# Will this change to a Trainium2 kernel pass its check?

The kernel runs 3 model parts in a row (pythia1b, helium, granmoe) on the 8 cores of one Trainium2 chip. It is written with Tile and Bass and kept as a source tree under src/, which a build step joins into one file. The check builds it, runs it in the instruction-level simulator with the race detector on, and compares the outputs with a reference. The source before the change passes.

## The change

~~~diff
--- a/src/helium/body.py
+++ b/src/helium/body.py
@@ -16,6 +16,7 @@
     k.joined, k.gated = [None] * 7, [None] * 7
     k.act.preload_act_table_set("natural_log_exp_and_others")
     filled = gate_up.together(k, (0, 1, 2))
+    k.g0 = filled
     norm.root(k, 1)
     k.act.preload_act_table_set("silu_and_others")
     gate_up.scale(k, 0, filled)
@@ -26,6 +27,8 @@
             halves = [(slice(96 * n, 96 * n + 96), k.a["piece_b"][:, n, :]) for n in range(2)]
             k.pieces_b = to_rows(k, k.a["own_b"], halves, 1, ("dve", "dve"), k.folded_b)
         gate_up.scale(k, f + 2, filled if f == 0 else gate_up.single(k, f + 2))
+        if f == 1:
+            k.g3 = k.now("pe")
     gate_up.join(k, 4)
     gate_up.join(k, 5)
     gate_up.scale(k, 6, gate_up.single(k, 6))
--- a/src/schedule.py
+++ b/src/schedule.py
@@ -31,32 +31,33 @@
         exchange.all_sent(k)
     store.decoded(k)
 def layer_one(k):
-    exchange.beacon(k, "start")
-    exchange.record(k, 0)
-    k.hold(k.act, k.now("sp"))
     for sp_half, act_half in zip(load.prompt(k, 0), load.prompt(k, 1)):
         k.stream.load(k.sp, *sp_half)
         k.stream.load(k.act, *act_half)
     vectors.load_gains(k)
     vectors.load_small(k)
-    prompt.front(k)
-    exchange.beacon(k, "normed", k.normed[1])
-    exchange.record(k, 1)
-    k.stream.feed(load.projections(k) + load.up(k) + load.out(k), k.normed[1])
+    k.stream.feed(load.projections(k) + load.up(k) + load.out(k))
     vectors.load_rest(k)
     k.stream.feed(g_load.projections(k) + g_load.past(k, "k_past", "k_past"))
+    prompt.front(k)
     prompt.projections(k)
     k.stream.feed(h_load.gate(k) + h_load.up_low(k), k.k_filled)
     prompt.attention_and_up(k)
+    exchange.beacon(k, "kfilled", k.k_filled)
     k.hold(k.pool, k.softmax_done)
     project.clear(k)
     second.up_first_half(k)
+    exchange.beacon(k, "up", k.up_done)
+    k.stream.feed(h_load.up_high(k), k.up_done)
+    exchange.record(k, 0, 1)
     second.down_second_half(k)
     second.turn_keys(k)
+    exchange.beacon(k, "keys", k.keys_read)
+    exchange.record(k, 2)
     k.folded_b = [second.gather_half_b(k, lane) for lane in range(2)][-1]
     prepare.repeat_keys(k)
-    rest = h_load.up_high(k) + h_load.down(k) + g_load.past(k, "v_past", "v_stage") + g_load.output(k)
-    k.stream.feed(rest, arrival(k, "y1"), sent(k, "y1"), k.keys_read)
+    rest = h_load.down(k) + g_load.past(k, "v_past", "v_stage") + g_load.output(k)
+    k.rest = rest
     second.down_early(k, range(0, 8, 2))
     h_body.squares(k, 0)
     second.down_early(k, range(8, 16, 2))
@@ -65,6 +66,10 @@
 def layer_two(k):
     h_body.inputs(k)
     h_body.gate_and_up(k)
+    exchange.beacon(k, "g0", k.g0)
+    exchange.beacon(k, "g3", k.g3)
+    exchange.record(k, 3)
+    k.stream.feed(k.rest, arrival(k, "y1"), sent(k, "y1"), k.keys_read)
     exchange.signal(k, "gated", k.gate_up_done)
     prepare.clear_parts(k)
     h_body.down_first(k)
~~~

## Review

The diff moves the calls exchange.beacon and exchange.record in src/schedule.py and adds new beacon names such as kfilled, up, keys, g0 and g3. Where are beacon and record defined and called over src/, and where are signal, arrival, sent, hold and now defined?

~~~text
$ grep -rnE 'beacon|record\(|def (signal|arrival|sent|all_sent|hold|now|feed|load)\b|k\.rest\b|k\.g0|k\.g3|keys_read|up_done|k_filled' src
src/schedule.py:19:        section.finish("x w_v w_q w_k h_a h_m", k.up_done)
src/schedule.py:20:        section.finish("w_gate h_up_lo h_up_hi", k.gate_up_done)
src/schedule.py:34:    exchange.beacon(k, "start")
src/schedule.py:35:    exchange.record(k, 0)
src/schedule.py:43:    exchange.beacon(k, "normed", k.normed[1])
src/schedule.py:44:    exchange.record(k, 1)
src/schedule.py:49:    k.stream.feed(h_load.gate(k) + h_load.up_low(k), k.k_filled)
src/schedule.py:59:    k.stream.feed(rest, arrival(k, "y1"), sent(k, "y1"), k.keys_read)
src/schedule.py:68:    exchange.signal(k, "gated", k.gate_up_done)
src/common/kit.py:21:    def hold(self, engine, *marks):
src/common/kit.py:29:    def now(self, engine):
src/common/stream.py:7:    def load(self, queue, name, out, in_, *after):
src/common/stream.py:16:    def feed(self, loads, *after):
src/common/order.py:14:    def now(self):
src/common/order.py:63:def hold(k, engine, marks):
src/common/exchange.py:47:def all_sent(k):
src/common/exchange.py:50:    k.pool.wait_ge(k.beacon_sent, len(k.beacons))
src/common/exchange.py:53:def arrival(k, name):
src/common/exchange.py:55:def sent(k, name):
src/common/exchange.py:57:def signal(k, name, *after):
src/common/exchange.py:71:def beacon(k, name, *after):
src/common/exchange.py:72:    sems = [k.tc.alloc_semaphore(f"beacon_{name}_{r}") for r in range(CORES)]
src/common/exchange.py:73:    if not hasattr(k, "beacons"):
src/common/exchange.py:74:        k.beacons, k.beacon_sent = [], k.tc.alloc_semaphore("beacon_sent")
src/common/exchange.py:75:    k.beacons.append(sems)
src/common/exchange.py:83:        k.pool.remote_sem_update(sems[rank], k.beacon_sent, root.pnc, root.rid, mask)
src/common/exchange.py:87:def record(k, *which):
src/common/exchange.py:88:    for sems in [k.beacons[w] for w in which]:
src/pythia1b/project.py:27:    k.hold(k.dve, k.k_filled, k.biases_made)
src/pythia1b/prompt.py:32:    k.k_filled = k.done("pe", last)
src/pythia1b/second.py:12:    k.up_done = k.now("pe")
src/granmoe/prepare.py:25:    k.keys_read = k.done("pe", last)
src/granmoe/prepare.py:26:    return k.keys_read
src/granmoe/prepare.py:36:    k.hold(k.pool, k.gate_up_done)
src/granmoe/prepare.py:39:    k.hold(k.dve, k.loaded["v_stage"], k.gate_up_done)
src/build.py:158:def load(name):
src/helium/body.py:33:    k.gate_up_done = k.now("pe")
~~~

The grep put beacon and record at src/common/exchange.py lines 71 and 87, signal, arrival, sent and all_sent at lines 47 to 57, and hold and now in src/common/order.py and src/common/kit.py. What semaphores does each beacon allocate?

~~~text
$ cat -n src/common/exchange.py | sed -n '1,80p'
1	from typing import NamedTuple
2	from concourse.libnrt import PhysicalAddress
3	from concourse.replica_groups import get_dma_mask_from_physical, logical_to_physical_core_id
4	from src.common.order import Mark
5	from src.common.shapes import CORES, OWN
6	NODE_CORES, ALL_ENGINES = 128, 16
7	class Port:
8	    def __init__(self, k, name):
9	        self.arrived, self.sent = (k.tc.alloc_semaphore(f"{kind}_{name}") for kind in ("arrived", "sent"))
10	        self.total, self.own = 0, k.pool.remote_dma_broadcast_local_sem_inc
11	def _open(k, name, after):
12	    port = k.ports[name] = Port(k, name)
13	    k.hold(k.pool, *after)
14	    return port
15	def _send(k, name, out, in_, after, **pattern):
16	    port = _open(k, name, after)
17	    inst = k.pool.remote_dma_broadcast_einops(out, in_, port.arrived, port.sent, **pattern)
18	    port.total = inst.ins.remote_sem_inc()
19	class Job(NamedTuple):
20	    name: str
21	    transfers: list
22	    after: tuple
23	    from_root: bool = True
24	def to_root(k, jobs):
25	    ports = [Port(k, job.name) for job in jobs]
26	    for port, job in zip(ports, jobs):
27	        senders = range(0 if job.from_root else 1, CORES)
28	        port.total, port.own = sum(_engines(r) for r in senders) * len(job.transfers), ALL_ENGINES * len(job.transfers)
29	        k.ports[job.name] = port
30	    for arm in k.pool.switch_core_id(n=NODE_CORES):
31	        rank = arm.logical % CORES
32	        root = PhysicalAddress.from_phys(logical_to_physical_core_id(arm.logical - rank))
33	        mask = get_dma_mask_from_physical(arm.pa.phys, root.phys)
34	        assert mask.bit_count() == _engines(rank)
35	        for port, job in zip(ports, jobs):
36	            for mark in job.after:
37	                k.pool.wait_ge(mark.sem, mark.value)
38	            sent = 0
39	            if rank or job.from_root:
40	                for to, source in job.transfers:
41	                    k.pool.remote_dma(to(rank), source, port.arrived, port.sent, root.pnc, root.rid, mask)
42	                    sent += _engines(rank)
43	            if rank:
44	                k.pool.sem_inc(port.arrived, port.total)
45	            if sent < port.own:
46	                k.pool.sem_inc(port.sent, port.own - sent)
47	def all_sent(k):
48	    for name in k.ports:
49	        k.hold(k.pool, sent(k, name))
50	    k.pool.wait_ge(k.beacon_sent, len(k.beacons))
51	def _engines(rank):
52	    return ALL_ENGINES if rank < CORES // 2 else 8
53	def arrival(k, name):
54	    return Mark(k.ports[name].arrived, k.ports[name].total, None)
55	def sent(k, name):
56	    return Mark(k.ports[name].sent, k.ports[name].own, None)
57	def signal(k, name, *after):
58	    port = _open(k, name, after)
59	    inst = k.pool.remote_sem_update_broadcast(port.arrived, port.sent)
60	    port.total = inst.ins.remote_sem_inc()
61	def scatter(k, name, send, recv, *after):
62	    _send(k, name, recv, send, after, rearrange="R p S t -> S p R t")
63	def lane_of(ap, lane):
64	    return ap.rearrange("p (i j) t -> p j i t", j=2)[:, lane]
65	def both_lanes(ap):
66	    return ap.rearrange("p (i j) t -> p i (j t)", j=2)
67	def gather(k, name, mine, every, *after):
68	    _send(k, name, every, mine, after, repeat="R p f -> S p R f")
69	def row_transfer(piece, rows):
70	    return lambda rank: rows[:, rank * OWN : (rank + 1) * OWN], piece
71	def beacon(k, name, *after):
72	    sems = [k.tc.alloc_semaphore(f"beacon_{name}_{r}") for r in range(CORES)]
73	    if not hasattr(k, "beacons"):
74	        k.beacons, k.beacon_sent = [], k.tc.alloc_semaphore("beacon_sent")
75	    k.beacons.append(sems)
76	    for arm in k.pool.switch_core_id(n=NODE_CORES):
77	        rank = arm.logical % CORES
78	        root = PhysicalAddress.from_phys(logical_to_physical_core_id(arm.logical - rank))
79	        mask = get_dma_mask_from_physical(arm.pa.phys, root.phys)
80	        mask &= -mask
~~~

The first grep listed src/schedule.py as the file that holds almost every moved call, beside now and hold in src/common/order.py. What is the order of calls in src/schedule.py before the change, up to line 80, and where do all_sent and the finishing sections stand?

~~~text
$ cat -n src/schedule.py | sed -n '1,80p'
1	from src.common import consts, exchange, store, vectors
2	from src.common.exchange import arrival, row_transfer, sent
3	from src.granmoe import body as g_body
4	from src.granmoe import finish as g_finish
5	from src.granmoe import load as g_load
6	from src.granmoe import prepare
7	from src.granmoe import project
8	from src.helium import body as h_body
9	from src.helium import load as h_load
10	from src.pythia1b import load, prompt, second
11	def run(k):
12	    with k.open("constants", ends=("pool",)):
13	        consts.emit(k)
14	        prepare.constants(k)
15	    with k.open("stack") as section:
16	        layer_one(k)
17	        layer_two(k)
18	        layer_three(k)
19	        section.finish("x w_v w_q w_k h_a h_m", k.up_done)
20	        section.finish("w_gate h_up_lo h_up_hi", k.gate_up_done)
21	        store.rows_landed(k, section, "rows_b", arrival(k, "part_h1"))
22	        section.finish("rows_early", k.piece_early)
23	        section.finish("rows_h0 rows_h1", *k.pieces_h)
24	    store.prompt_b(k)
25	    for rows, out in (("rows_early", store.prompt_early), ("rows_h0", store.helium_0), ("rows_h1", store.helium_1), ("rows_late", store.prompt_late)):
26	        with k.open(rows) as section:
27	            store.rows_landed(k, section, rows)
28	        out(k)
29	    with k.open("final"):
30	        g_finish.fold(k, 1)
31	        exchange.all_sent(k)
32	    store.decoded(k)
33	def layer_one(k):
34	    exchange.beacon(k, "start")
35	    exchange.record(k, 0)
36	    k.hold(k.act, k.now("sp"))
37	    for sp_half, act_half in zip(load.prompt(k, 0), load.prompt(k, 1)):
38	        k.stream.load(k.sp, *sp_half)
39	        k.stream.load(k.act, *act_half)
40	    vectors.load_gains(k)
41	    vectors.load_small(k)
42	    prompt.front(k)
43	    exchange.beacon(k, "normed", k.normed[1])
44	    exchange.record(k, 1)
45	    k.stream.feed(load.projections(k) + load.up(k) + load.out(k), k.normed[1])
46	    vectors.load_rest(k)
47	    k.stream.feed(g_load.projections(k) + g_load.past(k, "k_past", "k_past"))
48	    prompt.projections(k)
49	    k.stream.feed(h_load.gate(k) + h_load.up_low(k), k.k_filled)
50	    prompt.attention_and_up(k)
51	    k.hold(k.pool, k.softmax_done)
52	    project.clear(k)
53	    second.up_first_half(k)
54	    second.down_second_half(k)
55	    second.turn_keys(k)
56	    k.folded_b = [second.gather_half_b(k, lane) for lane in range(2)][-1]
57	    prepare.repeat_keys(k)
58	    rest = h_load.up_high(k) + h_load.down(k) + g_load.past(k, "v_past", "v_stage") + g_load.output(k)
59	    k.stream.feed(rest, arrival(k, "y1"), sent(k, "y1"), k.keys_read)
60	    second.down_early(k, range(0, 8, 2))
61	    h_body.squares(k, 0)
62	    second.down_early(k, range(8, 16, 2))
63	    second.send_early(k)
64	    h_body.squares(k, 1)
65	def layer_two(k):
66	    h_body.inputs(k)
67	    h_body.gate_and_up(k)
68	    exchange.signal(k, "gated", k.gate_up_done)
69	    prepare.clear_parts(k)
70	    h_body.down_first(k)
71	    gated = arrival(k, "gated")
72	    jobs = [row_transfer(k.a["piece_b"][:, n, :], k.a["rows_b"][:, n]) for n in range(2)]
73	    exchange.to_root(k, [exchange.Job("rows_b", jobs, (*k.pieces_b, gated))])
74	    exchange.gather(k, "x", k.a["send_x"], k.a["recv_x"], k.shared, gated)
75	    h_body.early_rows(k)
76	    g_body.take(h_body.down_lane(k, 0))
77	    h_body.send_lane(k, 0)
78	    exchange.to_root(k, [exchange.Job("rows_early", [row_transfer(k.a["piece_early"], k.a["rows_early"])], (k.piece_early,))])
79	    prepare.sort_values(k)
80	def layer_three(k):
~~~

The lines through 80 showed that beacon allocates one semaphore per core, and line 83 in the first grep that the pool queue updates them; the rest of it was cut off at line 80. What does the remainder of beacon do with its after marks, and what does record wait on and write?

~~~text
$ cat -n src/common/exchange.py | sed -n '71,110p'
71	def beacon(k, name, *after):
72	    sems = [k.tc.alloc_semaphore(f"beacon_{name}_{r}") for r in range(CORES)]
73	    if not hasattr(k, "beacons"):
74	        k.beacons, k.beacon_sent = [], k.tc.alloc_semaphore("beacon_sent")
75	    k.beacons.append(sems)
76	    for arm in k.pool.switch_core_id(n=NODE_CORES):
77	        rank = arm.logical % CORES
78	        root = PhysicalAddress.from_phys(logical_to_physical_core_id(arm.logical - rank))
79	        mask = get_dma_mask_from_physical(arm.pa.phys, root.phys)
80	        mask &= -mask
81	        for mark in after:
82	            k.pool.wait_ge(mark.sem, mark.value)
83	        k.pool.remote_sem_update(sems[rank], k.beacon_sent, root.pnc, root.rid, mask)
84	        if rank:
85	            for r in range(CORES):
86	                k.pool.sem_inc(sems[r], 1)
87	def record(k, *which):
88	    for sems in [k.beacons[w] for w in which]:
89	        for r in (4, 0, 1, 5, 2, 6, 3, 7):
90	            k.sp.wait_ge(sems[r], 1)
91	            k.done("sp", k.sp.nop())
~~~

The first grep named src/common/order.py lines 14 and 63 as the definitions of now and hold, on which the new marks g0 and g3 and the older mark up_done rest. How is a mark made, and how is it waited upon?

~~~text
$ cat -n src/common/order.py | sed -n '1,80p'
1	from typing import NamedTuple
2	ENGINES = ("pe", "act", "dve", "pool", "sp")
3	class Mark(NamedTuple):
4	    sem: object
5	    value: int
6	    section: str | None
7	class Count:
8	    def __init__(self, k, name, step=1):
9	        self.k, self.sem, self.step, self.value = k, k.tc.alloc_semaphore(name), step, 0
10	    def mark(self, inst):
11	        inst.then_inc(self.sem, self.step)
12	        self.value += self.step
13	        return self.now()
14	    def now(self):
15	        return Mark(self.sem, self.value, self.k.section.name)
16	class Bank:
17	    def __init__(self, number):
18	        self.number, self.free = number, ()
19	class Section:
20	    def __init__(self, k, name, ends):
21	        self.k, self.name, self.ends, self.finished = k, name, ends, {}
22	    def finish(self, names, *marks):
23	        for name in names.split():
24	            self.finished[name] = marks
25	    def __enter__(self):
26	        k = self.k
27	        assert k.section is None
28	        k.section, k.seen = self, {}
29	        for count in k.all_counts():
30	            count.value = 0
31	        for bank in k.banks:
32	            bank.free = ()
33	        k.a.touched.clear()
34	        k.loaded.clear()
35	        self.done = {}
36	        k.tc.no_sync_barrier()
37	        self.critical = k.tc.tile_critical(name=self.name, done=self.done)
38	        self.critical.__enter__()
39	        return self
40	    def __exit__(self, kind, value, trace):
41	        k = self.k
42	        if kind is None:
43	            self.list_done()
44	        k.section = None
45	        stop = self.critical.__exit__(kind, value, trace)
46	        if kind is None:
47	            k.tc.no_sync_barrier()
48	        return stop
49	    def list_done(self):
50	        k = self.k
51	        ends = [k.counts[name].now() for name in self.ends if k.counts[name].value]
52	        lists = {(m.sem, m.value): [] for marks in self.finished.values() for m in marks}
53	        free = {f"bank{b.number}": b.free for b in k.banks}
54	        for name in sorted(k.a.touched):
55	            marks = self.finished.get(name) or free.get(name) or ends
56	            for mark in marks:
57	                assert mark.section == self.name, f"{name}: finished at a mark of section {mark.section}"
58	                lists.setdefault((mark.sem, mark.value), []).append(k.a.whole(name))
59	        for c in k.all_counts():
60	            if c.value:
61	                lists.setdefault((c.sem, c.value), [])
62	        self.done.update(lists)
63	def hold(k, engine, marks):
64	    for mark in marks:
65	        if mark is None:
66	            continue
67	        assert mark.section in (None, k.section.name), f"a mark of section {mark.section} is waited for in {k.section.name}"
68	        key = (id(engine), id(mark.sem))
69	        if k.seen.get(key, 0) < mark.value:
70	            engine.wait_ge(mark.sem, mark.value)
71	            k.seen[key] = mark.value
~~~

The first grep named src/common/stream.py lines 7 and 16 as load and feed, and the change moves h_load.up_high and the remaining loads to other feeds. Which queues does feed use, and on which engine does it place the wait for its after marks?

~~~text
$ cat -n src/common/stream.py | sed -n '1,60p'
1	from src.common.order import Count
2	SLOTS = 8
3	class Stream:
4	    def __init__(self, k):
5	        self.k, self.next = k, 0
6	        self.slots = [Count(k, f"stream_{n}", step=16) for n in range(SLOTS)]
7	    def load(self, queue, name, out, in_, *after):
8	        k, slot = self.k, self.slots[self.next % SLOTS]
9	        self.next += 1
10	        k.hold(queue, *after)
11	        if slot.value:
12	            k.hold(queue, slot.now())
13	        k.loaded[name] = slot.mark(queue.dma_start(out=out, in_=in_))
14	    def marks(self, name):
15	        return [mark for part, mark in self.k.loaded.items() if part.rstrip("0123456789") == name]
16	    def feed(self, loads, *after):
17	        for name, out, in_ in loads:
18	            self.load(self.k.sp, name, out, in_, *after)
~~~

The lines of src/common showed that feed waits on the sp queue, that beacon waits on pool, and that beacon 4 (g3) has no record in the diff. Several of the changed loads lose or swap waits. Where are their destination tiles such as h_up_hi, w_gate, v_stage and k_past placed, and which lines allocate semaphores or set all_counts?

~~~text
$ grep -rnE 'h_up_hi|h_up_lo|w_gate|v_stage|k_past|w_up|w_out|w_down|h_down|def all_counts|alloc_semaphore|normed|\"x\"' src
src/main.py:14:        "pythia1b_w_up": COLUMNS, "pythia1b_b_up": VECTOR, "pythia1b_w_down": ROWS, "pythia1b_b_down": VECTOR,
src/main.py:15:        "helium_w_gate": COLUMNS, "helium_w_up": COLUMNS, "helium_w_down": ROWS,
src/main.py:17:        "granmoe_k_past": HEADS, "granmoe_v_past": HEADS,
src/schedule.py:20:        section.finish("w_gate h_up_lo h_up_hi", k.gate_up_done)
src/schedule.py:43:    exchange.beacon(k, "normed", k.normed[1])
src/schedule.py:45:    k.stream.feed(load.projections(k) + load.up(k) + load.out(k), k.normed[1])
src/schedule.py:47:    k.stream.feed(g_load.projections(k) + g_load.past(k, "k_past", "k_past"))
src/schedule.py:58:    rest = h_load.up_high(k) + h_load.down(k) + g_load.past(k, "v_past", "v_stage") + g_load.output(k)
src/schedule.py:74:    exchange.gather(k, "x", k.a["send_x"], k.a["recv_x"], k.shared, gated)
src/common/kit.py:17:    def all_counts(self):
src/common/order.py:9:        self.k, self.sem, self.step, self.value = k, k.tc.alloc_semaphore(name), step, 0
src/common/exchange.py:9:        self.arrived, self.sent = (k.tc.alloc_semaphore(f"{kind}_{name}") for kind in ("arrived", "sent"))
src/common/exchange.py:72:    sems = [k.tc.alloc_semaphore(f"beacon_{name}_{r}") for r in range(CORES)]
src/common/exchange.py:74:        k.beacons, k.beacon_sent = [], k.tc.alloc_semaphore("beacon_sent")
src/pythia1b/norm.py:5:    x, root = k.a["x"][:, n, :], k.a["norm_scale"][:, n : n + 1]
src/pythia1b/norm.py:11:    x, stats, moments, sums = k.a["x"], k.a["stats"], k.a["moments"], k.a["act_sums"]
src/pythia1b/norm.py:26:    normed0 = scale(k, 0, moments[:, 0, 0:1], ALU.subtract, root0)
src/pythia1b/norm.py:27:    normed2 = scale(k, 2, moments[:, 1, 0:1], ALU.subtract, root2)
src/pythia1b/norm.py:28:    normed1 = scale(k, 1, sums[:, 1:2], ALU.add, root1)
src/pythia1b/norm.py:29:    k.normed = (normed0, normed1, normed2)
src/pythia1b/spread.py:9:    k.hold(k.pe, k.normed[n])
src/pythia1b/spread.py:13:    x = k.a["x"][:, n, :].rearrange("p (i q j) -> p i j q", i=2, j=LANES)
src/pythia1b/mlp.py:9:    w = by_tile(k.a["w_up"], LANES)
src/pythia1b/mlp.py:13:        k.hold(k.pe, k.loaded[f"w_up{d // 4}"], k.h_m_ready[d])
src/pythia1b/mlp.py:28:        parts.append((f"w_down{f // 2}", k.hid_ready[half, f], k.a["w_down"][:, f, :], k.a[HIDDEN_OF[half]][:, f, tokens]))
src/pythia1b/plan.py:4:    ("x", "w1", 0, (P, 3, 2048), BF16, "front", "front"),
src/pythia1b/plan.py:10:    ("w_up", "w2", 0, (P, 2, 8192), BF16, "front", "up"),
src/pythia1b/plan.py:12:    ("w_down", "w3", 8192, (P, 8, 2048), BF16, "front", "decode"),
src/pythia1b/load.py:6:    return [(f"x{n}_{part}", k.a["x"][:, n, cols], x[:, n, cols]) for n in range(3)]
src/pythia1b/load.py:14:    w = rows_by_block(k.ins["pythia1b_w_up"], 2, LANES)
src/pythia1b/load.py:16:    return [(f"w_up{i}", k.a["w_up"][:, block, cols], w[:, block, cols]) for i, (block, cols) in enumerate(parts)]
src/pythia1b/load.py:18:    down = k.ins["pythia1b_w_down"].rearrange("(p j) d -> p j d", p=P)
src/pythia1b/load.py:20:    return loads + [(f"w_down{i}", k.a["w_down"][:, 2 * i : 2 * i + 2, :], down[:, 2 * i : 2 * i + 2, :]) for i in range(4)]
src/granmoe/project.py:17:    k.hold(k.pe, arrival(k, "x"))
src/granmoe/plan.py:6:    ("k_past", "act", 36864, (ROWS, SEQS, LANES * HEAD), BF16, "front", "down_b"),
src/granmoe/plan.py:7:    ("v_stage", "act", 36864, (ROWS, SEQS, LANES * HEAD), BF16, "down_a", "decode"),
src/granmoe/prepare.py:16:    k.hold(k.pe, k.loaded["k_past"])
src/granmoe/prepare.py:22:                keys = k.a["k_past"][:, b, HEAD * lane : HEAD * (lane + 1)]
src/granmoe/prepare.py:39:    k.hold(k.dve, k.loaded["v_stage"], k.gate_up_done)
src/granmoe/prepare.py:41:        source = k.a["v_stage"].rearrange("p b (l e) -> p l b e", l=LANES)[:, lane]
(57 lines in all)
~~~

The output was cut at 40 of 57 lines; it placed k_past and v_stage both at region act offset 36864 and x at region w1 offset 0, and showed no place for h_up_hi. Which tile rows with region, offset, shape, first and last phase exist over src/?

~~~text
$ grep -rnE '^ +\("\w+", "(w[0-9]|act)", [0-9]+, .*BF16|^ *\("(h_|w_|k_past|v_|g_)' src
src/pythia1b/plan.py:4:    ("x", "w1", 0, (P, 3, 2048), BF16, "front", "front"),
src/pythia1b/plan.py:5:    ("w_v", "w1", 12288, (P, 2, 2048), BF16, "front", "qk"),
src/pythia1b/plan.py:6:    ("w_q", "w1", 20480, (P, 2, 2048), BF16, "front", "qk"),
src/pythia1b/plan.py:7:    ("w_k", "w1", 28672, (P, 2, 2048), BF16, "front", "qk"),
src/pythia1b/plan.py:8:    ("h_a", "w1", 36864, (P, TILES, T), BF16, "front", "qk"),
src/pythia1b/plan.py:9:    ("h_m", "w1", 49280, (P, TILES, T), BF16, "front", "up"),
src/pythia1b/plan.py:10:    ("w_up", "w2", 0, (P, 2, 8192), BF16, "front", "up"),
src/pythia1b/plan.py:11:    ("w_o", "w3", 0, (P, 2, 2048), BF16, "front", "decode"),
src/pythia1b/plan.py:12:    ("w_down", "w3", 8192, (P, 8, 2048), BF16, "front", "decode"),
src/pythia1b/plan.py:13:    ("hid_b", "act", 0, (P, 8, HALF), BF16, "attend", "down_b"),
src/pythia1b/plan.py:14:    ("hid_a", "act", 3072, (P, 8, HALF), BF16, "up", "decode"),
src/pythia1b/plan.py:15:    ("q_t", "act", 6144, (P, 2, T), BF16, "qk", "attend"),
src/pythia1b/plan.py:16:    ("k_t", "act", 7680, (P, 2, T), BF16, "qk", "attend"),
src/pythia1b/plan.py:17:    ("trig_raw", "act", 9216, (48, 2, 8, 32), BF16, "front", "front"),
src/pythia1b/plan.py:18:    ("junk", "act", 12288, (P, 2048), BF16, "front", "front"),
src/pythia1b/plan.py:19:    ("v_r", "act", 13824, (P, 3, OWN), BF16, "qk", "attend"),
src/pythia1b/plan.py:20:    ("probs", "act", 11520, (P, 3, T), BF16, "attend", "attend"),
src/pythia1b/plan.py:21:    ("probs_t", "act", 9216, (P, 3, T), BF16, "attend", "attend"),
src/pythia1b/plan.py:22:    ("mix_t", "act", 15360, (P, 2, T), BF16, "attend", "decode"),
src/pythia1b/plan.py:23:    ("rope_tab", "act", 16896, (64, 2, T), BF16, "front", "attend"),
src/pythia1b/plan.py:25:    ("x_own", "act", 66176, (P, 3, OWN), BF16, "front", "decode"),
src/pythia1b/plan.py:26:    ("send_b", "act", 21504, (P, TILES, HALF), BF16, "down_b", "down_a"),
src/pythia1b/plan.py:27:    ("recv_b0", "act", 27648, (P, 8, HALF), BF16, "front", "down_a"),
src/pythia1b/plan.py:28:    ("recv_b1", "act", 30720, (P, 8, HALF), BF16, "front", "down_a"),
src/pythia1b/plan.py:29:    ("recv_y0", "act", 6144, (P, 8, HALF), BF16, "down_b", "decode"),
src/pythia1b/plan.py:30:    ("recv_y1", "act", 9216, (P, 8, HALF), BF16, "down_b", "decode"),
src/pythia1b/plan.py:31:    ("send_early", "w1", 56832, (P, TILES, EARLY), BF16, "down_b", "hdown"),
src/pythia1b/plan.py:32:    ("recv_early", "act", 16896, (P, 8, 2 * EARLY), BF16, "down_b", "hdown"),
src/pythia1b/plan.py:33:    ("send_late", "w1", 26624, (P, TILES, LATE), BF16, "hdown", "decode"),
src/pythia1b/plan.py:34:    ("recv_late", "w1", 42496, (P, 8, 2 * LATE), BF16, "hdown", "decode"),
src/pythia1b/plan.py:39:    ("piece_b", "act", 67712, (96, 2, OWN), BF16, "gate_up", "hdown"),
src/pythia1b/plan.py:40:    ("piece_early", "w1", 37376, (P, OWN), BF16, "hdown", "decode"),
src/pythia1b/plan.py:41:    ("piece_late", "w1", 37888, (LATE, OWN), BF16, "decode", "decode"),
src/pythia1b/plan.py:42:    ("rows_b", "w1", 14336, (96, 2, 2048), BF16, "hdown", "final"),
src/pythia1b/plan.py:43:    ("rows_early", "w1", 28672, (P, 2048), BF16, "hdown", "final"),
src/pythia1b/plan.py:44:    ("rows_late", "w1", 32768, (LATE, 2048), BF16, "hdown", "final"),
src/pythia1b/plan.py:49:    ("rows_up", "act", 18432, (1, 1024), BF16, "front", "front"),
src/pythia1b/plan.py:50:    ("rows_out", "act", 20480, (3, OWN), BF16, "front", "front"),
src/granmoe/plan.py:6:    ("k_past", "act", 36864, (ROWS, SEQS, LANES * HEAD), BF16, "front", "down_b"),
src/granmoe/plan.py:7:    ("v_stage", "act", 36864, (ROWS, SEQS, LANES * HEAD), BF16, "down_a", "decode"),
(85 lines in all)
~~~

The rows placed x, w_v, w_q, w_k, h_a and h_m in w1 and w_up in w2 at offset 0, and the 40-line limit cut off the helium rows, so h_up_hi is still without a place. The module h_load in src/schedule.py comes from src/helium: where do its rows lie, and which lines there read or load these tiles?

~~~text
$ grep -rnE '"(w[0-9]|act)", [0-9]+, |h_up|k\.loaded|return \[|k\.hold\(|filled' src/helium
src/helium/down.py:10:        k.hold(k.pe, k.loaded[f"h_down{f // 3}"], k.joined[f])
src/helium/down.py:15:def keep_part(k, d, bank, filled, name):
src/helium/down.py:18:    k.hold(engine, filled)
src/helium/body.py:18:    filled = gate_up.together(k, (0, 1, 2))
src/helium/body.py:21:    gate_up.scale(k, 0, filled)
src/helium/body.py:22:    gate_up.scale(k, 1, filled)
src/helium/body.py:28:        gate_up.scale(k, f + 2, filled if f == 0 else gate_up.single(k, f + 2))
src/helium/norm.py:8:    k.hold(k.dve, arrival(k, f"y{lane}"))
src/helium/norm.py:13:    k.hold(k.act, arrival(k, f"y{lane}"), *free)
src/helium/norm.py:16:    k.hold(k.dve, *k.squared)
src/helium/norm.py:20:    k.hold(k.pe, k.square_sums)
src/helium/norm.py:24:    k.hold(k.act, k.done("pe", last))
src/helium/plan.py:5:    ("w_gate", "w1", 0, (P, 8, 2 * HIDDEN), BF16, "attend", "gate_up"),
src/helium/plan.py:6:    ("h_up_lo", "w1", 28160, (P, 6, 2 * HIDDEN), BF16, "attend", "gate_up"),
src/helium/plan.py:7:    ("h_up_hi", "w1", 49280, (P, 2, 2 * HIDDEN), BF16, "down_b", "gate_up"),
src/helium/plan.py:8:    ("h_down", "w2", 0, (P, 7, 2048), BF16, "down_b", "hdown"),
src/helium/plan.py:9:    ("h_sq", "act", 21504, (P, 2, 8, HALF), BF16, "gate_up", "gate_up"),
src/helium/plan.py:10:    ("h_in0", "act", 27648, (P, 8, HALF), BF16, "gate_up", "gate_up"),
src/helium/plan.py:11:    ("h_in1", "act", 30720, (P, 8, HALF), BF16, "gate_up", "gate_up"),
src/helium/plan.py:12:    ("h_hid", "act", 0, (P, 7, HALF), BF16, "gate_up", "hdown"),
src/helium/plan.py:13:    ("h_root", "act", 14336, (P, HALF), F32, "gate_up", "gate_up"),
src/helium/plan.py:14:    ("h_tmp0", "act", 33792, (P, 2, HALF), F32, "gate_up", "gate_up"),
src/helium/plan.py:15:    ("h_tmp1", "act", 35328, (P, 2, HALF), F32, "gate_up", "gate_up"),
src/helium/plan.py:16:    ("send_h", "act", 21504, (P, TILES, HALF), BF16, "hdown", "decode"),
src/helium/plan.py:18:    ("recv_h0", "act", 27648, (P, 8, HALF), BF16, "hdown", "decode"),
src/helium/plan.py:19:    ("recv_h1", "act", 30720, (P, 8, HALF), BF16, "hdown", "decode"),
src/helium/plan.py:20:    ("recv_x", "w1", 22528, (P, 8, 192), BF16, "hdown", "decode"),
src/helium/plan.py:21:    ("own_h", "act", 14336, (P, 2, HALF), BF16, "decode", "decode"),
src/helium/plan.py:22:    ("piece_h", "w1", 25600, (96, 2, OWN), BF16, "decode", "decode"),
src/helium/plan.py:23:    ("rows_h0", "w1", 0, (96, 2048), BF16, "hdown", "final"),
src/helium/plan.py:24:    ("rows_h1", "w1", 4096, (96, 2048), BF16, "hdown", "final"),
src/helium/finish.py:6:    k.hold(k.pe, arrival(k, f"part_h{j}"))
src/helium/finish.py:9:    k.hold(k.dve, add_parts(k, out, k.a[f"recv_h{j}"]))
src/helium/load.py:12:    return _blocks(k, "w_up", "h_up_lo", 0, 3, 3)
src/helium/load.py:14:    return _blocks(k, "w_up", "h_up_hi", 6, 2)
src/helium/load.py:18:    return [*parts, ("h_down2", k.a["h_down"][: tile_rows(last), last, :], w[768:880, :])]
src/helium/gate_up.py:7:        block, load = k.a["w_gate"][:, i, :], k.loaded[f"w_gate{i // 2}"]
src/helium/gate_up.py:9:        block, load = k.a["h_up_lo"][:, i, :], k.loaded[f"h_up_lo{i // 3}"]
src/helium/gate_up.py:11:        block, load = k.a["h_up_hi"][:, i - 6, :], k.loaded["h_up_hi0"]
src/helium/gate_up.py:15:    w, loaded = _weights(k, ("w_gate", "h_up")[which], i, lane, f)
(45 lines in all)
~~~

The helium rows placed h_up_hi at w1 49280, phase down_b, where h_m lies until phase up, and src/granmoe/prepare.py waits for v_stage. Beacon 4 (g3) is sent to the root and the change records 0 to 3. How do the libraries treat a semaphore increment from another core that no instruction waits for, at a clear or the kernel's end?

~~~text
$ grep -rnE '(def (remote_sem_update|alloc_semaphore|free_semaphore|clear_sem\w*|sem_clear\w*|range_clear|tile_critical|no_sync_barrier)\b|[Uu]nwaited|not waited|never waited|in.flight.*sem|sem.*in.flight|nonzero.*sem|sem\w* .*(at (the )?(kernel|program) (end|exit)|end of (the )?(kernel|program)))' lib/concourse
(library or docs, not printed)
~~~

The library grep pointed to tile.py 1217 for remote_sem_update and open_sends.py 654 for sends, neither yet an answer. h_up_hi over h_m rests on k.up_done, and g0 on the value returned by gate_up.together. Which lines read h_m, mark the pe count and return filled marks?

~~~text
$ grep -rnE 'def (together|single|scale|up_\w+|up|done|mark|hidden|attention_and_up)\b|k\.done\("pe"|up_done|"h_m"|mlp\.|h_m_ready|filled|_weights\(|by_tile\(k\.a|return k\.done|_mark\b' src
src/schedule.py:19:        section.finish("x w_v w_q w_k h_a h_m", k.up_done)
src/schedule.py:20:        section.finish("w_gate h_up_lo h_up_hi", k.gate_up_done)
src/schedule.py:49:    k.stream.feed(h_load.gate(k) + h_load.up_low(k), k.k_filled)
src/schedule.py:68:    exchange.signal(k, "gated", k.gate_up_done)
src/common/kit.py:23:    def done(self, engine, inst):
src/common/order.py:10:    def mark(self, inst):
src/common/vectors.py:41:    k.hold(k.act, k.done("pe", _transposed(k, "rows_ln", 8, 8, ln)))
src/common/vectors.py:63:    k.hold(k.act, k.done("pe", last))
src/common/fold.py:6:    return k.done("pe", last)
src/common/fold.py:27:        turned.append(k.done("pe", last))
src/common/norms.py:8:    return k.done("dve", k.dve.bn_aggr(moments, stats))
src/common/norms.py:11:    return k.done("act", k.act.activation(out, out, ACT.Exp, scale=-0.5))
src/common/norms.py:16:    return k.done("act", k.act.activation(junk, rows, ACT.Square, bias=sums[:, 1:2], accum_out=sums[:, 2:3]))
src/pythia1b/norm.py:4:def scale(k, n, mean, op, *marks):
src/pythia1b/norm.py:7:    return k.done("dve", k.dve.tensor_scalar(x, x, mean, root, op, ALU.mult))
src/pythia1b/spread.py:16:    return k.done("pe", last)
src/pythia1b/spread.py:17:def evacuate(k, pair, filled):
src/pythia1b/spread.py:19:    k.hold(k.dve, filled, k.gains_made)
src/pythia1b/spread.py:26:        k.h_m_ready[d] = k.done("act", k.act.activation(k.a["h_m"][:, d, :], out[:, d % 2, :], ACT.Identity, bias=bias, scale=gain))
src/pythia1b/spread.py:27:    k.release(bank_of(pair), k.h_m_ready[2 * pair + 1])
src/pythia1b/mlp.py:8:def up(k, f, half, bank):
src/pythia1b/mlp.py:9:    w = by_tile(k.a["w_up"], LANES)
src/pythia1b/mlp.py:13:        k.hold(k.pe, k.loaded[f"w_up{d // 4}"], k.h_m_ready[d])
src/pythia1b/mlp.py:15:        last = k.pe.matmul(out, cols, k.a["h_m"][:, d, tokens_of(half)], start=d == 0, stop=d == TILES - 1)
src/pythia1b/mlp.py:16:    return k.done("pe", last)
src/pythia1b/mlp.py:17:def gelu(k, f, half, bank, filled):
src/pythia1b/mlp.py:18:    k.hold(k.act, filled)
src/pythia1b/mlp.py:40:            k.hold(k.act, k.done("pe", last))
src/pythia1b/project.py:7:    w = by_tile(k.a["w_v"], LANES)
src/pythia1b/project.py:17:    w = by_tile(k.a[name], LANES)
src/pythia1b/project.py:26:    k.hold(k.act, k.q_filled, k.biases_made)
src/pythia1b/project.py:27:    k.hold(k.dve, k.k_filled, k.biases_made)
src/pythia1b/project.py:35:    k.hold(k.act, k.v_filled)
src/pythia1b/rope.py:6:    return k.done("pe", k.pe.matmul(k.a.f32(bank, 64, T), k.a["turn"], k.a[name][0:64, 0, :], start=True, stop=True))
src/pythia1b/rope.py:14:    return k.done("dve", k.dve.tensor_tensor(v, tmp[:, 0, :], tmp[:, 1, :], ALU.add))
src/pythia1b/plan.py:9:    ("h_m", "w1", 49280, (P, TILES, T), BF16, "front", "up"),
src/pythia1b/prompt.py:6:    k.h_a_ready, k.h_m_ready, k.hid_ready, k.turned = [None] * 16, [None] * 16, {}, []
src/pythia1b/prompt.py:14:    filled = {}
src/pythia1b/prompt.py:17:            filled[pair] = spread.transpose(k, n, pair)
src/pythia1b/prompt.py:20:        spread.evacuate(k, pair, filled[pair])
(100 lines in all)
~~~

The lines printed showed h_m read by the matmul of src/pythia1b/mlp.py line 15, marked at line 16; the cut list did not show together's return, which stays open. The library grep's tile.py and open_sends.py leads leave the g3 arrival open. Do the pages say what happens to an increment from another core that meets no wait before the semaphores are reset or the kernel ends?

~~~text
$ grep -rnE 'remote_sem_update|[Ss]emaphores? .*(reset|cleared|zero)|(reset|clear|zero)\w* .*semaphores?|(arriv|remote|peer|other core).*(before|after|until) .*(end|exit|return|finish|reset|clear)' docs
(library or docs, not printed)
~~~

The lines printed from docs/ did not say whether an arrival without a wait is rejected. Does the check accept beacon g3, which no record waits for?

## Verdict

1. The change drops beacons start and normed, adds kfilled, up, keys, g0 and g3 (indices 0 to 4), loads weights without normed[1], loads h_up_hi after up_done, and feeds k.rest in layer_two.
2. h_up_hi begins at w1 49280, as h_m does (helium/plan.py 7, pythia1b/plan.py 9). The matmul at mlp.py 15 reads h_m and is marked at line 16; stream.py 10 holds sp for up_done. Likely safe; second.py was not read around line 12.
3. v_stage shares act 36864 with k_past; the feed of k.rest keeps keys_read, y1 arrival and y1 sent. This point is closed.
4. x ends at 12288 (3 x 2048 x 2 bytes), where w_v starts, so that early load does not touch x. Other early destinations were not all compared and stay open, likely safe.
5. Beacon lines 81-82 wait for marks made earlier, and record lines 88-90 wait for semaphores of beacons emitted earlier, so a deadlock is unlikely. The type of g0 is unread.
6. Previously record(0) and record(1) waited for both beacons. Now record covers 0, 1, 2 and 3; g3 is index 4. Each core sends it to the root (exchange.py 83), but no wait there meets it. all_sent (line 50) waits for the local beacon_sent count of 5, which is no wait on a g3 semaphore, and Section exit uses no_sync_barrier (order.py 47). The increment is unordered with the root's end or reset. This weighs most: semaphore race, though the detector's rule was not read.

Forecast: semaphore race.

## The check

~~~text
tile_stack_pythia1b_helium_granmoe.py: 42 modules, 1604 lines
E   concourse.bass_interp.WorkerRaceCondition: Worker process crashed during simulation: 1 (exit code 1)
E   Worker 1 raised bass_rust.SemaphoreRace: Pool (I-13053) clears semaphore 161:beacon_g3_0 from 1 to 0 but is not ordered after these increments of it, which may then land after it:
E     core 0 (I-7287) (incremented it to 1)
1 failed
~~~

## Finding the cause

The check reported a semaphore race: Pool clears beacon_g3_0 without an order after the increment from core 0, which agrees with the missing record of index 4. Which other semaphores, besides those of g3, does check.log name in a race?

~~~text
$ grep -rnE 'SemaphoreRace|clears semaphore|beacon_|not ordered' check.log
30:bass_rust.SemaphoreRace: Pool (I-13053) clears semaphore 161:beacon_g3_0 from 1 to 0 but is not ordered after these increments of it, which may then land after it:
46:E   Worker 1 raised bass_rust.SemaphoreRace: Pool (I-13053) clears semaphore 161:beacon_g3_0 from 1 to 0 but is not ordered after these increments of it, which may then land after it:
~~~

The sp engine is where a record of beacon 4 would have to stand. The done helper of src/common/kit.py is used by record but its body has not been printed. How does done count an sp nop, and do the sp counts belong to all_counts that a section's end lists?

~~~text
$ cat -n src/common/kit.py | sed -n '1,45p'
1	from concourse import mybir
2	from src.common.order import ENGINES, Bank, Count, Section, hold
3	from src.common.stream import Stream
4	ALU = mybir.AluOpType
5	ACT = mybir.ActivationFunctionType
6	class Kit:
7	    def __init__(self, tc, arena, ins, outs):
8	        self.tc, self.nc, self.a, self.ins, self.outs = tc, tc.nc, arena, ins, outs
9	        self.pe, self.act, self.dve = tc.nc.tensor, tc.nc.scalar, tc.nc.vector
10	        self.pool, self.sp = tc.nc.gpsimd, tc.nc.sync
11	        self.counts = {name: Count(self, "count_" + name) for name in ENGINES}
12	        self.banks = [Bank(b) for b in range(8)]
13	        self.section, self.seen = None, {}
14	        self.stream = Stream(self)
15	        self.small = {name: Count(self, "small_" + name, step=16) for name in ("gains", "trig", "biases", "rest")}
16	        self.loaded, self.ports, self.squared = {}, {}, ()
17	    def all_counts(self):
18	        return [*self.counts.values(), *self.stream.slots, *self.small.values()]
19	    def open(self, name, ends=("pe", "act", "dve")):
20	        return Section(self, name, ends)
21	    def hold(self, engine, *marks):
22	        hold(self, engine, marks)
23	    def done(self, engine, inst):
24	        return self.counts[engine].mark(inst)
25	    def settle(self, engine, inst):
26	        mark = self.done(engine, inst)
27	        self.hold(getattr(self, engine), mark)
28	        return mark
29	    def now(self, engine):
30	        return self.counts[engine].now()
31	    def bank(self, number):
32	        self.hold(self.pe, *self.banks[number].free)
33	        self.banks[number].free = ()
34	    def release(self, number, *marks):
35	        self.banks[number].free += marks
~~~

check.log names beacon_g3_0 alone, at lines 30 and 46. Lines 17 to 24 of src/common/kit.py put the sp count among all_counts, so a record enters the section's end list as the other records do. Does a record of beacon 4 on sp, after the feed of k.rest, order the clear behind the arrivals without holding those loads back?

The message names Pool clearing beacon_g3_0 from 1 to 0 on worker 1, which is core 0, without an order after core 0's own remote increment to 1. exchange.py line 83 sends sems[rank] to the root, and rank 0 has no local sem_inc, since line 84 skips it. The change emits five beacons, kfilled, up, keys, g0 and g3, as indices 0 to 4, but its records cover 0, 1, 2 and 3. No sp wait from exchange.py line 90 meets the g3 semaphores. all_sent at line 50 waits for beacon_sent, the sender's count, which does not order the arrival at the root before the clear. The added beacon g3 line in layer_two, left without a record, set it off; the two beacons of the old source were both recorded.

~~~diff
--- a/src/schedule.py
+++ b/src/schedule.py
@@ -70,6 +70,7 @@
     exchange.beacon(k, "g3", k.g3)
     exchange.record(k, 3)
     k.stream.feed(k.rest, arrival(k, "y1"), sent(k, "y1"), k.keys_read)
+    exchange.record(k, 4)
     exchange.signal(k, "gated", k.gate_up_done)
     prepare.clear_parts(k)
     h_body.down_first(k)
~~~

The check likely passes: sp waits for each of the eight g3 semaphores and marks its count, which the section's end lists, so the clear comes after every arrival. The waits stand behind the k.rest loads on sp, and a deadlock is unlikely because the beacons are emitted before them.

~~~text
tile_stack_pythia1b_helium_granmoe.py: 42 modules, 1605 lines
Relative error of output 0 in the simulator: 4.123e-03
Relative error of output 1 in the simulator: 4.886e-03
Relative error of output 2 in the simulator: 4.890e-03
1 passed
~~~

## Why

In src/schedule.py the change emits beacons kfilled, up, keys, g0 and g3 as indices 0 to 4, but records only 0 to 3. Each core's remote_sem_update at line 83 of src/common/exchange.py names a g3 semaphore, and no record makes sp wait for it. all_sent has Pool wait for beacon_sent, not for a g3 semaphore. The run raised SemaphoreRace on worker 1: Pool's clear of beacon_g3_0 was not ordered after core 0's increment. Adding exchange.record(k, 4) after the feed of k.rest, with nothing else changed, made the check pass; the runs do not separate the sp waits from the counted nops that record also adds.

Read before the verdict: src/common/exchange.py:1-80, src/schedule.py:1-80, src/common/exchange.py:71-110, src/common/order.py:1-80, src/common/stream.py:1-60.
